# Will this change to a Trainium2 kernel pass its check?

The kernel runs 3 model parts in a row (tinyllama, hgrn, minicpm2) on the 8 cores of one Trainium2 chip. It is written with Tile and Bass and kept as a source tree under src/, which a build step joins into one file. The check builds it, runs it in the instruction-level simulator with the race detector on, and compares the outputs with a reference. The source before the change passes.

## The change

~~~diff
--- a/src/tinyllama/inputs.py
+++ b/src/tinyllama/inputs.py
@@ -37,15 +37,24 @@
         cx.nc.gpsimd.tensor_copy(wkv[:, :, i * 64 : i * 64 + 64], raw[:, i])
 def turn(cx, t):
     nc, x = cx.nc, cx["x_tiles"][t]
-    h = cx["h1"] if t else cx.tile("h1", [128, KT, 384], BF16)
+    if t == 0:
+        cx.tile("h1", [128, KT, 384], BF16)
+        nc.vector.tensor_copy(cx.tile("gain32", [128, KT], F32)[:], cx["gain1"][:])
+    h, tokens = cx["h1"], slice(t * 128, t * 128 + 128)
     columns = x[:].rearrange("p (c kt) -> p kt c", kt=KT)
     for g in range(0, KT, 4):
-        ps = cx.bank([128, 4, 128], BF16, (0, 1))
+        ps = cx.bank([128, 4, 128], BF16, (0, 1, 2))
         for i in range(4):
             transpose.to_bank(cx, ps[:, i, :], [(0, columns[:, g + i, :])])
-        gain = cx["gain1"][:, g : g + 4].unsqueeze(2).to_broadcast([128, 4, 128])
-        nc.vector.tensor_tensor(out=h[:, g : g + 4, t * 128 : t * 128 + 128], in0=ps[:], in1=gain, op=ALU.mult)
-    sums = cx["sums1"] if t else cx.tile("sums1", [128, TT], F32)
-    junk = cx.tile("junk", [128, 2048], BF16)
-    nc.scalar.activation(out=junk[:], in_=x[:], func=ACT.Square, accum_out=sums[:, t : t + 1])
+        if g == 8:
+            for i in range(4):
+                nc.scalar.activation(out=h[:, g + i, tokens], in_=ps[:, i, :], func=ACT.Copy, scale=cx["gain32"][:, g + i : g + i + 1])
+        else:
+            gain = cx["gain1"][:, g : g + 4].unsqueeze(2).to_broadcast([128, 4, 128])
+            nc.vector.tensor_tensor(out=h[:, g : g + 4, tokens], in0=ps[:], in1=gain, op=ALU.mult)
+def square(cx):
+    sums = cx.tile("sums1", [128, TT], F32)
+    for t, x in enumerate(cx["x_tiles"]):
+        junk = cx.tile("junk", [128, 2048], BF16)
+        cx.nc.scalar.activation(out=junk[:], in_=x[:], func=ACT.Square, accum_out=sums[:, t : t + 1])
 
--- a/src/tinyllama/plan.py
+++ b/src/tinyllama/plan.py
@@ -4,7 +4,7 @@
 from src.tinyllama.config import HIDDEN, KT
 BUFFERS = [
     ("x", 4096, "in", "qkv", 3), ("x_own", 1536, "in", "proj"), ("junk", 4096, "in", "qkv"), ("h1", 12288, "in", "qkv"),
-    ("sums1", 12, "in", "qkv"), ("gain1", 32, "in", "qkv"), ("wkv", 4096, "in", "qkv"),
+    ("sums1", 12, "in", "qkv"), ("gain1", 32, "in", "qkv"), ("gain32", 64, "in", "qkv"), ("wkv", 4096, "in", "qkv"),
     ("angles", 768, "in", "qkv", 2), ("turned", 1536, "qkv", "attn", 2), ("row1", 1536, "qkv", "qkv"),
     ("raw_kv", 768, "qkv", "attn"), ("raw_q", 1536, "qkv", "attn"), ("rot", 1024, "attn", "attn", 6),
     ("qT", 1536, "qkv", "attn"), ("kT", 768, "qkv", "attn"), ("v", 384, "qkv", "attn"),
--- a/src/tinyllama/qkv.py
+++ b/src/tinyllama/qkv.py
@@ -8,6 +8,7 @@
     inputs.join_kv(cx)
     for t in range(TT):
         inputs.turn(cx, t)
+    inputs.square(cx)
     banks = [cx.bank([128, 384], F32, (b,)) for b in BANKS]
     weights = [lambda k: cx["wkv"][:, k, :], *(lambda k, m=m: cx.stream.ktile("wq", k)[:, m * 128 : m * 128 + 128] for m in range(2))]
     for k in range(KT):
~~~

## Review

Nothing has been printed yet beyond the change, which moves the squares behind the turns, adds bank 2 to the turn rotation and adds the tile gain32. Which files lie under src/, so that the memory placement, the bank helper and the qkv stage can be opened?

~~~text
$ wc -l src/*
    1 src/NAME
  206 src/build.py
   33 src/common/arena.py
    6 src/common/chunks.py
   43 src/common/consts.py
   28 src/common/ctx.py
   74 src/common/exchange.py
   19 src/common/glu.py
   13 src/common/matmul.py
   52 src/common/norm.py
   51 src/common/residual.py
   14 src/common/softmax.py
   59 src/common/stream.py
   16 src/common/timeline.py
    6 src/common/transpose.py
   31 src/common/vectors.py
    9 src/common/weave.py
   13 src/hgrn/config.py
   20 src/hgrn/finish.py
   41 src/hgrn/gates.py
   64 src/hgrn/mlp.py
   44 src/hgrn/plan.py
   20 src/hgrn/project.py
   19 src/hgrn/scan.py
    8 src/main.py
   14 src/minicpm2/cache.py
   16 src/minicpm2/config.py
   23 src/minicpm2/finish.py
   39 src/minicpm2/mix.py
   29 src/minicpm2/mlp.py
   40 src/minicpm2/plan.py
   21 src/minicpm2/project.py
   57 src/minicpm2/qkv.py
   12 src/minicpm2/scores.py
  137 src/schedule.py
   59 src/tinyllama/attention.py
   14 src/tinyllama/config.py
   14 src/tinyllama/finish.py
   50 src/tinyllama/inputs.py
   56 src/tinyllama/mlp.py
   52 src/tinyllama/plan.py
   26 src/tinyllama/project.py
   50 src/tinyllama/qkv.py
 1599 total
~~~

The listing showed 43 files, among them src/tinyllama/inputs.py with 50 lines, src/tinyllama/qkv.py with 50 and src/tinyllama/plan.py with 52. What does inputs.py do before and around turn, and which tiles does it allocate?

~~~text
$ cat -n src/tinyllama/inputs.py | sed -n '1,50p'
1	from concourse import bass
2	from src.common import transpose
3	from src.common.ctx import ACT, ALU, BF16, F32
4	from src.tinyllama.config import KT, TT
5	def load(cx):
6	    nc, x = cx.nc, cx.ins["tinyllama_x"].rearrange("(t p) d -> t p d", p=128)
7	    nc.sync.dma_start(out=cx.tile("gain1", [128, KT], BF16)[:], in_=cx.ins["tinyllama_g_a"].rearrange("(p kt) -> p kt", kt=KT))
8	    cx.live["x_tiles"] = [cx.tile("x", [128, 2048], BF16) for _ in range(TT)]
9	    for t, tile in enumerate(cx["x_tiles"]):
10	        nc.sync.dma_start(out=tile[:], in_=x[t])
11	        if t == 1:
12	            cx.stream.feed("wkv_raw")
13	    cx.stream.feed("wq")
14	def load_angles(cx):
15	    nc = cx.nc
16	    for name in ("tinyllama_cos", "tinyllama_sin"):
17	        a = cx.tile("angles", [128, TT, 4, 32], BF16)
18	        nc.scalar.dma_start(out=a[:, :, 0, :], in_=cx.ins[name].rearrange("(t p) e -> p t e", p=128))
19	        cx.live[name] = a
20	def load_own(cx):
21	    nc = cx.nc
22	    t = cx.tile("x_own", [128, TT, 256], BF16)
23	    src = cx.ins["tinyllama_x"][:, bass.ds(cx.pid * 256, 256)]
24	    nc.sync.dma_start(out=t[:], in_=src.rearrange("(t p) d -> p t d", p=128))
25	def spread(cx):
26	    cx.live["angle_banks"] = []
27	    for name in ("tinyllama_cos", "tinyllama_sin"):
28	        a = cx[name]
29	        for i in range(1, 4):
30	            cx.nc.gpsimd.tensor_copy(a[:, :, i, :], a[:, :, 0, :])
31	        ps = cx.bank([128, 384], BF16, (2, 3))
32	        transpose.to_bank(cx, ps, [(t * 128, a[:, t].rearrange("p r e -> p (r e)")) for t in range(TT)])
33	        cx["angle_banks"].append(ps)
34	def join_kv(cx):
35	    raw, wkv = cx.stream.arrived["wkv_raw"][0], cx.tile("wkv", [128, KT, 128], BF16)
36	    for i in range(2):
37	        cx.nc.gpsimd.tensor_copy(wkv[:, :, i * 64 : i * 64 + 64], raw[:, i])
38	def turn(cx, t):
39	    nc, x = cx.nc, cx["x_tiles"][t]
40	    h = cx["h1"] if t else cx.tile("h1", [128, KT, 384], BF16)
41	    columns = x[:].rearrange("p (c kt) -> p kt c", kt=KT)
42	    for g in range(0, KT, 4):
43	        ps = cx.bank([128, 4, 128], BF16, (0, 1))
44	        for i in range(4):
45	            transpose.to_bank(cx, ps[:, i, :], [(0, columns[:, g + i, :])])
46	        gain = cx["gain1"][:, g : g + 4].unsqueeze(2).to_broadcast([128, 4, 128])
47	        nc.vector.tensor_tensor(out=h[:, g : g + 4, t * 128 : t * 128 + 128], in0=ps[:], in1=gain, op=ALU.mult)
48	    sums = cx["sums1"] if t else cx.tile("sums1", [128, TT], F32)
49	    junk = cx.tile("junk", [128, 2048], BF16)
50	    nc.scalar.activation(out=junk[:], in_=x[:], func=ACT.Square, accum_out=sums[:, t : t + 1])
~~~

Lines 31 to 33 of inputs.py show spread taking banks 2 and 3 for the two angle tiles and keeping them in angle_banks, while the changed turn would rotate over 0, 1 and 2. When does qkv.py call spread, who reads angle_banks, and what is BANKS?

~~~text
$ cat -n src/tinyllama/qkv.py | sed -n '1,50p'
1	from src.common import norm, transpose
2	from src.common.ctx import ALU, BF16, F32
3	from src.tinyllama import inputs
4	from src.tinyllama.config import D, KT, TT
5	BANKS = (4, 5, 6)
6	def run(cx):
7	    nc = cx.nc
8	    inputs.join_kv(cx)
9	    for t in range(TT):
10	        inputs.turn(cx, t)
11	    banks = [cx.bank([128, 384], F32, (b,)) for b in BANKS]
12	    weights = [lambda k: cx["wkv"][:, k, :], *(lambda k, m=m: cx.stream.ktile("wq", k)[:, m * 128 : m * 128 + 128] for m in range(2))]
13	    for k in range(KT):
14	        if k == 4:
15	            inputs.spread(cx)
16	        if k == 11:
17	            _tables(cx)
18	        for ps, w in zip(banks, weights):
19	            nc.tensor.matmul(ps[:], lhsT=w(k), rhs=cx["h1"][:, k, :], start=k == 0, stop=k == KT - 1)
20	    kv, q0, q1 = banks
21	    raw_kv, raw_q = cx.tile("raw_kv", [128, 384], BF16), cx.tile("raw_q", [128, 2, 384], BF16)
22	    nc.scalar.mul(raw_kv[0:64], kv[0:64], 0.125)
23	    nc.vector.tensor_copy(raw_q[:, 0, :], q0[:])
24	    nc.scalar.copy(raw_q[:, 1, :], q1[:])
25	    nc.vector.tensor_copy(raw_kv[64:128], kv[64:128])
26	    cx.tile("qT", [128, 2, 384], BF16), cx.tile("kT", [128, 384], BF16), cx.tile("v", [128, TT, 64], BF16)
27	def _tables(cx):
28	    scale = cx.live["scale1"] = norm.scale_columns(cx, cx["sums1"][:], D)
29	    row = norm.row_broadcast(cx, scale, "row1", (7,))
30	    cx.live["tables"] = [cx.tile("turned", [128, 384], F32) for _ in range(2)]
31	    for ps, out in zip(cx["angle_banks"], cx["tables"]):
32	        cx.nc.vector.tensor_tensor(out=out[:], in0=ps[:], in1=row[:], op=ALU.mult)
33	def tile(cx, t):
34	    nc, tokens = cx.nc, slice(t * 128, t * 128 + 128)
35	    kv, q, qT, kT = cx["raw_kv"], cx["raw_q"], cx["qT"], cx["kT"]
36	    _rotate(cx, kv[0:64, tokens].unsqueeze(1), tokens, kT[0:64, tokens].unsqueeze(1))
37	    nc.scalar.copy(kT[64:128, tokens], kT[0:64, tokens])
38	    _rotate(cx, q[:, :, tokens], tokens, qT[:, :, tokens])
39	    ps = cx.bank([128, 64], BF16, (7,))
40	    transpose.to_bank(cx, ps, [(0, kv[64:128, tokens])])
41	    nc.vector.tensor_scalar(out=cx["v"][:, t, :], in0=ps[:], scalar1=cx["scale1"][:, t : t + 1], scalar2=None, op0=ALU.mult)
42	def _rotate(cx, raw, tokens, out):
43	    nc, (n, m, width) = cx.nc, raw.shape
44	    cos, sin = (x[:n, tokens].unsqueeze(1).to_broadcast([n, m, width]) for x in cx["tables"])
45	    swapped = cx.bank([128, m, width], F32, (7,))
46	    nc.tensor.matmul(swapped[:n], lhsT=cx["turn"][:n, :n], rhs=raw, start=True, stop=True)
47	    straight, crossed = cx.tile("rot", [128, m, width], F32), cx.tile("rot", [128, m, width], F32)
48	    nc.gpsimd.tensor_tensor(out=straight[:n], in0=raw, in1=cos, op=ALU.mult)
49	    nc.vector.tensor_tensor(out=crossed[:n], in0=swapped[:n], in1=sin, op=ALU.mult)
50	    nc.vector.tensor_tensor(out=out, in0=straight[:n], in1=crossed[:n], op=ALU.add)
~~~

Line 43 of inputs.py shows turn using banks 0 and 1. How do bank and tile in src/common/ctx.py allocate memory?

~~~text
$ cat -n src/common/ctx.py | sed -n '1,28p'
1	from concourse import mybir
2	BF16, F32, I32 = mybir.dt.bfloat16, mybir.dt.float32, mybir.dt.int32
3	ALU, ACT = mybir.AluOpType, mybir.ActivationFunctionType
4	BANK = 2048
5	class Ctx:
6	    def __init__(self, tc, ins, outs, sbuf, psum, places):
7	        self.tc, self.nc, self.ins, self.outs = tc, tc.nc, ins, outs
8	        self.sbuf, self.psum, self.places = sbuf, psum, places
9	        self.live, self.turns = {}, {}
10	        self.pid = self.nc.sync.partition_id()
11	    def tile(self, name, shape, dtype, chunk=""):
12	        place = name + chunk if name + chunk in self.places else name
13	        offset, step, slots = self.places[place]
14	        turn = self.turns.get(place, 0)
15	        self.turns[place] = turn + 1
16	        size = 2 if dtype == BF16 else 4
17	        for n in shape[1:]:
18	            size *= n
19	        assert size <= step, f"{name}: {size} bytes in a buffer of {step}"
20	        t = self.sbuf.tile(list(shape), dtype, offset=offset + (turn % slots) * step, name=f"{name}{turn}")
21	        self.live[name + chunk] = t
22	        return t
23	    def __getitem__(self, name):
24	        return self.live[name]
25	    def bank(self, shape, dtype, ring):
26	        turn = self.turns.get(ring, 0)
27	        self.turns[ring] = turn + 1
28	        return self.psum.tile(list(shape), dtype, offset=ring[turn % len(ring)] * BANK, name=f"bank{ring[turn % len(ring)]}")
~~~

qkv.py line 9 runs the turns before line 15 calls spread, and line 31 reads angle_banks; ctx.py lines 25 to 28 key the bank counter by ring and place a tile at the ring's bank times 2048. What does plan.py give to the tiles and their lifetimes?

~~~text
$ cat -n src/tinyllama/plan.py | sed -n '1,52p'
1	from src.common.chunks import A, B
2	from src.common.ctx import BF16, F32
3	from src.common.stream import Load, by_ktiles
4	from src.tinyllama.config import HIDDEN, KT
5	BUFFERS = [
6	    ("x", 4096, "in", "qkv", 3), ("x_own", 1536, "in", "proj"), ("junk", 4096, "in", "qkv"), ("h1", 12288, "in", "qkv"),
7	    ("sums1", 12, "in", "qkv"), ("gain1", 32, "in", "qkv"), ("wkv", 4096, "in", "qkv"),
8	    ("angles", 768, "in", "qkv", 2), ("turned", 1536, "qkv", "attn", 2), ("row1", 1536, "qkv", "qkv"),
9	    ("raw_kv", 768, "qkv", "attn"), ("raw_q", 1536, "qkv", "attn"), ("rot", 1024, "attn", "attn", 6),
10	    ("qT", 1536, "qkv", "attn"), ("kT", 768, "qkv", "attn"), ("v", 384, "qkv", "attn"),
11	    ("p", 768, "attn", "attn", 7), ("pT", 768, "attn", "attn", 5),
12	    ("mixT", 768, "attn", "upA", 2), ("mix_all", 6144, "in", "proj", 2),
13	    ("xn1", 1536, "proj", "mid", 2), ("xg1", 768, "proj", "upB", 2), ("xg1_allA", 6144, "in", "upA"), ("xg1_allB", 6144, "in", "upB"),
14	    ("row2", 768, "upA", "upB", 2), ("hid1A", 2304, "upA", "upB"), ("hid1B", 2304, "upA", "downB"),
15	    ("part1", 6144, "upA", "gatesB"), ("recv1A", 6144, "proj", "upB"), ("recv1B", 6144, "upB", "mid"),
16	    ("y0", 768, "upB", "up3", 2), ("y0g", 768, "upB", "tail", 2), ("y0g_allA", 6144, "upA", "gatesA"), ("y0g_allB", 6144, "upB", "gatesB"),
17	]
18	def _p_major(name, chunk):
19	    def piece(k):
20	        def fill(ins, t):
21	            return [(t[:], ins[name].rearrange("(p kt) n -> p kt n", kt=KT)[:, k : k + chunk])]
22	        return fill
23	    return piece
24	def _kv_piece(ins, t):
25	    return [(t[:, i], ins["tinyllama_w_" + x].rearrange("(p kt) n -> p kt n", kt=KT)) for i, x in enumerate("kv")]
26	def _down_last(ins, t):
27	    return [(t[0:64, 0], ins["tinyllama_w_down"][640:704])]
28	def _pad(nc, t):
29	    nc.vector.memset(t[64:128, 0], 0.0)
30	_down = by_ktiles(5, 2048, 1, lambda ins: [(0, ins["tinyllama_w_down"][0:640])])
31	LOADS = [
32	    Load("wkv_raw", "in", "qkv", [([128, 2, KT, 64], _kv_piece)]),
33	    Load("wq", "in", "qkv", [([128, 4, 256], _p_major("tinyllama_w_q", 4)(k)) for k in range(0, KT, 4)]),
34	    Load("wo1", "in", "proj", by_ktiles(KT, 256, 4, lambda ins: [(0, ins["tinyllama_w_o"])])),
35	    Load("wgu1", "in", "upB", by_ktiles(KT, 2 * HIDDEN + 64, 1, lambda ins: [(0, ins["tinyllama_w_gate"]), (HIDDEN + 64, ins["tinyllama_w_up"])])),
36	    Load("wd1", "in", "downB", _down + [([128, 1, 2048], _down_last, _pad)]),
37	]
38	def join_ends(cx):
39	    for t in cx.stream.arrived["wgu1"]:
40	        cx.nc.scalar.copy(t[:, :, HIDDEN : HIDDEN + 64], t[:, :, 2 * HIDDEN :])
41	def _half(c):
42	    every = [128, 8, 2 * c.n]
43	    return {
44	        "mix": [("mix_all", c.name, every, BF16)],
45	        "xg1": [("xg1_all", c.name, every, BF16)],
46	        "xg1 sums ": [("sums_all", "xg1" + c.name, [8, c.n], F32)],
47	        "part1": [("recv1", c.name, every, BF16)],
48	        "y0g": [("y0g_all", c.name, every, BF16)],
49	        "y0g sums ": [("sums_all", "y0g" + c.name, [8, c.n], F32)],
50	        "y0": [("dram", "y0" + c.name, [8, c.n // c.groups, c.groups * 256], BF16)],
51	    }
52	EXCHANGES = {name + c.name: tiles for c in (A, B) for name, tiles in _half(c).items()}
~~~

The ctx.py lines take offset, step and slots from places, which plan.py and src/common/arena.py likely produce. How does arena.py place buffers, and would inserting gain32 shift or overlap another buffer?

~~~text
$ cat -n src/common/arena.py | sed -n '1,33p'
1	import random
2	from src.common.timeline import STAGE
3	LIMIT = 207 * 1024
4	ALIGN = 32
5	TRIES = 4000
6	def solve(buffers):
7	    rows = []
8	    for name, size, first, last, *slots in buffers:
9	        step, slots = -(-size // ALIGN) * ALIGN, slots[0] if slots else 1
10	        rows.append((step * slots, name, STAGE[first], STAGE[last], step, slots))
11	    assert len({r[1] for r in rows}) == len(rows), "two buffers share a name"
12	    tops = []
13	    for seed in range(TRIES):
14	        shuffle = random.Random(seed)
15	        weight = {r[1]: r[0] * (r[3] - r[2] + 2) * shuffle.uniform(0.4, 1.0) for r in rows}
16	        places, top = _place(sorted(rows, key=lambda r: (-weight[r[1]], r[1])))
17	        if top <= LIMIT:
18	            return places
19	        tops.append(top)
20	    raise AssertionError(f"no room: {min(tops)}; needed by stage {_needed(rows)}")
21	def _place(rows):
22	    placed, places = [], {}
23	    for total, name, first, last, step, slots in rows:
24	        at = 0
25	        for low, high in sorted((o, o + t) for o, t, f, l in placed if f <= last and first <= l):
26	            if at + total <= low:
27	                break
28	            at = max(at, high)
29	        placed.append((at, total, first, last))
30	        places[name] = (at, step, slots)
31	    return places, max(o + t for o, t, _, _ in placed)
32	def _needed(rows):
33	    return {stage: sum(r[0] for r in rows if r[2] <= n <= r[3]) for stage, n in STAGE.items()}
~~~

arena.py line 15 draws a random weight for each row in turn, so a new row moves the draws after it, and lines 17 to 20 refuse only if no seed fits under LIMIT. The order of turn, square and spread within qkv.py is known from lines 6 to 19 and the diff, but not what runs around that stage. In which order does src/schedule.py call load and run?

~~~text
$ cat -n src/schedule.py | sed -n '1,75p'
1	from concourse import bass, mybir
2	from src.common import arena, consts, matmul, vectors
3	from src.common.chunks import A, B, BODY, TAIL
4	from src.common.ctx import BF16, F32, Ctx
5	from src.common.exchange import Exchange
6	from src.common.stream import Stream
7	from src.common.weave import run as go, some
8	from src.tinyllama import plan as p1, inputs, qkv as qkv1, attention, project as project1, mlp as mlp1, finish as finish1
9	from src.hgrn import plan as p2, gates, scan, project as project2, mlp as mlp2, finish as finish2
10	from src.minicpm2 import plan as p3, cache, qkv as qkv3, scores, mix, project as project3, mlp as mlp3, finish as finish3
11	LOADS = p1.LOADS + p2.LOADS + p3.LOADS
12	BUFFERS = consts.BUFFERS + p1.BUFFERS + p2.BUFFERS + p3.BUFFERS + [b for load in LOADS for b in load.buffers()]
13	EXCHANGES = p1.EXCHANGES | p2.EXCHANGES | p3.EXCHANGES
14	GROUPS = (
15	    ("mixA", "mixB", "xg1A", "xg1B", "xg1 sums A", "xg1 sums B"),
16	    ("part1A", "y0gA", "y0g sums A"),
17	    ("zA", "part1B", "xg2A", "xg2 sums A", "y0gB", "y0g sums B"),
18	    ("zT", "xg2T", "xg2 sums T", "zD", "y0A", "part2T", "x3", "xg2D", "xg2 sums D", "part2A", "y0B"),
19	    ("m", "x4", "part2D", "y1A", "y2", "y1B"),
20	)
21	ORDERED = {getattr(mybir.EngineType, e) for e in ("PE", "Activation", "DVE", "Pool", "SP")}
22	ANY = tuple(range(7))
23	def run(tc, ins, outs):
24	    places = arena.solve(BUFFERS)
25	    with tc.tile_pool(name="arena", bufs=1) as sbuf, tc.psum_pool(name="banks", bufs=1) as psum:
26	        cx = Ctx(tc, dict(ins), outs, sbuf, psum, places)
27	        owned = bass.ds((cx.pid % 6) * 256, 256)
28	        for name in ("hgrn_w_o", "minicpm2_w_o"):
29	            cx.ins[name + "_own"] = cx.ins[name][:, owned]
30	        cx.stream = Stream(cx, LOADS)
31	        with tc.manual_schedule(engines=ORDERED):
32	            start(cx)
33	            minicpm2(cx, *hgrn(cx, tinyllama(cx)))
34	            cx.exchange.finish()
35	def start(cx):
36	    consts.warm(cx)
37	    consts.identity(cx, "ident", BF16)
38	    consts.identity(cx, "ident32", F32)
39	    inputs.load_angles(cx)
40	    inputs.load(cx)
41	    cx.stream.feed("wo1")
42	    cx.stream.feed("wgu1", count=10)
43	    inputs.load_own(cx)
44	    vectors.load(cx)
45	    cx.stream.feed("wgu1")
46	    cx.exchange = Exchange(cx, [[(name, EXCHANGES[name]) for name in group] for group in GROUPS])
47	def tinyllama(cx):
48	    qkv1.run(cx)
49	    consts.build(cx)
50	    attention.run(cx, {1: lambda: attention.send(cx, A), 2: lambda: attention.send(cx, B)})
51	    vectors.turn(cx)
52	    gates.prepare(cx)
53	    p1.join_ends(cx)
54	    first, second = project1.run(cx, A, 0), project1.run(cx, B, 1)
55	    some(first, 1)
56	    some(second, 1)
57	    go(first, second)
58	    up, scale = mlp1.up_by_rows(cx, A), mlp1.row(cx, A)
59	    cx.stream.hold(some(up, 1))
60	    cx.stream.feed("wd1", "wg2", "wp2", "wgu2", "k_past")
61	    some(up, 6)
62	    some(scale, 1)
63	    some(up, 3)
64	    go(scale)
65	    some(up, 4)
66	    scale, down = mlp1.row(cx, B), mlp1.down(cx, A, ANY)
67	    some(scale, 1)
68	    go(up)
69	    up = mlp1.up(cx, B, early=True)
70	    some(up, 1)
71	    go(scale)
72	    some(up, 2)
73	    go(down)
74	    return up
75	def hgrn(cx, up):
~~~

schedule.py line 31 fixes engine order. The new code calls scalar.activation with ACT.Copy and an AP as scale, which no line printed so far does in the old source. Where do the libraries define activation and any condition on Copy, scale or bias?

~~~text
$ grep -rnE 'def activation\b|ActivationFunctionType\.Copy|scale.*AP|Copy.*(bias|scale)|(bias|scale).*Copy' lib/concourse
(library or docs, not printed)
~~~

The search before pointed to lib/concourse/bass_core_rust.pyi line 489: what does activation demand of scale and bias for Copy?

~~~text
$ cat -n lib/concourse/bass_core_rust.pyi | sed -n '480,540p'
(library or docs, not printed)
~~~

The stub at lines 489 to 500 admits an AP as scale. Which lines of docs/ speak of Copy with a scale or of a per-partition scale?

~~~text
$ grep -rnE 'Copy|activation\(|per-partition scale|scale.*partition' docs
(library or docs, not printed)
~~~

docs/trainium-docs/engines/03-scalar-engine.md lines 17 and 101 give func of scale times input plus bias. ctx.py lines 20 and 28 give an explicit offset to the pool's tile method, and the offset rule for a pool tile is still unread. Which lines of the page docs/trainium-docs/programming-models/02-tile.md speak of an explicit offset, reused slots, release, manual schedules or a deadlock?

~~~text
$ grep -rnE 'offset=|manual_schedule|[Dd]eadlock|[Rr]eleas|same bytes' docs/trainium-docs/programming-models/02-tile.md
(library or docs, not printed)
~~~

02-tile.md line 48 says of tiles placed with offset= that a tile's first write waits until every tile written before it on bytes that it covers has been used for the last time. An ACT read of slice 0 may now overlap PE writes of slices 1 to 3: what does the PSUM page say of one bank read and written at once?

~~~text
$ grep -rnE 'same bank|one bank|whole bank|start=True|start flag|pending|concurrent|2 ?KiB zero|zero region' docs/trainium-docs/memories/02-psum.md
(library or docs, not printed)
~~~

02-psum.md line 206 states that Tile orders accesses bank by bank and that the race detector reports unordered accesses of two engines to the same quadrant of one bank, which answers the bank question. The minicpm2 plan stayed unread. Does the check on the changed kernel agree with the reading of the orders, banks and placement?

## Verdict

1. The change adds bank 2 to the turn's ring, gives the group g == 8 to ACT with a float32 gain, and moves the three squares behind the turns.
2. Bank 2: spread (inputs.py line 31, qkv.py line 15) takes it after the turns and keeps it until _tables. Three turns of four groups make 12 tiles, so the last turn tile lies in bank 2. ctx.py line 28 passes explicit offsets; 02-tile.md line 48 makes the first write wait for the older tile's last use, here an earlier DVE read. No cycle follows.
3. PE's four transposes precede the ACT reads in written order, and 02-psum.md line 206 says that Tile serialises accesses per bank, so ACT's read of slice 0 does not run beside PE's writes of slices 1 to 3.
4. The squares still precede scale_columns (qkv.py line 28), and x, junk and sums1 last through stage qkv in plan.py. The ACT copies wait on PE transposes and the gain32 copy, both written earlier.
5. gain32 lives from in to qkv, covering its readers. It shifts arena.py's random draws; line 25 there still separates declared lifetimes. Whether some seed still fits LIMIT, and whether a wrongly declared lifetime now bites, remains open, likely harmless.
6. The heaviest risk is ACT.Copy with a column scale: stub line 495 and 03-scalar-engine.md line 101 admit it, but no rule specific to Copy was read. It likely gives the same float32 product rounded to bfloat16.

Forecast: passes.

## The check

~~~text
tile_stack_tinyllama_hgrn_minicpm2.py: 41 modules, 1445 lines
Relative error of output 0 in the simulator: 4.647e-03
Relative error of output 1 in the simulator: 6.338e-03
Relative error of output 2 in the simulator: 6.594e-03
1 passed
~~~

## What the pass rests on

The run agreed with the answer: the changed kernel passed, with relative errors of 4.647e-03, 6.338e-03 and 6.594e-03 on the three outputs. Bank 2 now serves both the turns and the first angle tile of spread. Does the kernel still build if spread opens its bank ahead of the turns, while _tables still reads it after them?

Bank 2 is shared in time: at qkv.py line 15 spread takes it at k == 4, after the last turn has opened its tile there. This order guards the turns from a tile whose last use, the DVE read in _tables, stands behind them. With spread ahead of the turns, the third turn tile, also in bank 2, must wait for that DVE read. The read needs sums1 and stands behind the turns' DVE work, which waits on PE transposes behind that tile. Tile's scheduler should refuse this cycle.

~~~diff
--- a/src/tinyllama/qkv.py
+++ b/src/tinyllama/qkv.py
@@ -6,14 +6,13 @@
 def run(cx):
     nc = cx.nc
     inputs.join_kv(cx)
+    inputs.spread(cx)
     for t in range(TT):
         inputs.turn(cx, t)
     inputs.square(cx)
     banks = [cx.bank([128, 384], F32, (b,)) for b in BANKS]
     weights = [lambda k: cx["wkv"][:, k, :], *(lambda k, m=m: cx.stream.ktile("wq", k)[:, m * 128 : m * 128 + 128] for m in range(2))]
     for k in range(KT):
-        if k == 4:
-            inputs.spread(cx)
         if k == 11:
             _tables(cx)
         for ps, w in zip(banks, weights):
~~~

Likely a deadlock at the build: Tile's scheduler should stop on PE's first transpose into the third turn tile in bank 2, which waits for the release of the angle tile read later in _tables.

~~~text
tile_stack_tinyllama_hgrn_minicpm2.py: 41 modules, 1444 lines
E   concourse.bass_interp.DeadlockException: Deadlock detected!
E   Tile bank2_326 (needed by I-327, InstMatmult from src/common/transpose.py:6) is waiting for a slot of tag 'offset=4096 bytes=2048 bufs=1 align_bytes=32' of pool 'banks' (bufs=1); all of that tag's slots are held by bank2_300.
E   If the tiles on a line above must be live at the same time, raise bufs= for their tag or give some of them another tag.
E   If tiles on the same bytes must be live at the same time, give one of them other bytes, for example with offset= or a larger ring window.
Core 0 deadlocked waiting for tile slot bank2_326 (space=PSUM, bytes=262144, tag=Some("offset=4096 bytes=2048 bufs=1 align_bytes=32_banks_98")) in I-327
(cores stuck: [0]; every core's waits and its program are in check.log)
1 failed
~~~

## Why

In the changed kernel the turns in src/tinyllama/inputs.py rotate over banks 0, 1 and 2. After them, at k == 4 in src/tinyllama/qkv.py, spread takes bank 2 for its first angle tile, which _tables reads on DVE at k == 11; this version passed. With spread moved ahead of the turns, Tile's scheduler stopped the build: bank2_326, needed by a transpose, waited for the slot held by bank2_300. In the written order these fit the third turn tile and the first angle tile. The DVE read of that angle tile stands behind the turns' later multiplies, which need transposes written after the waiting one. The runs do not isolate the moved squares, gain32's placement or the ACT copies. The build passed where no turn tile was opened on an angle tile's bank between spread and _tables, and failed where some were.

Read before the verdict: src/tinyllama/inputs.py:1-50, src/tinyllama/qkv.py:1-50, src/common/ctx.py:1-28, src/tinyllama/plan.py:1-52, src/common/arena.py:1-33, src/schedule.py:1-75, lib/concourse/bass_core_rust.pyi:480-540.
